# Will this change to a Trainium2 kernel pass its check?

The kernel runs 4 model parts in a row (deberta, fastc, griffin, zamba) on the 8 cores of one Trainium2 chip. It is written with Tile and Bass and kept as a source tree under src/, which a build step joins into one file. The check builds it, runs it in the instruction-level simulator with the race detector on, and compares the outputs with a reference. The source before the change passes.

## The change

~~~diff
--- a/src/common/arena.py
+++ b/src/common/arena.py
@@ -21,7 +21,7 @@
         self.pe, self.act, self.dve, self.pool = (tc.alloc_semaphore("count_" + n) for n in ("pe", "act", "dve", "pool"))
         for name in ("scored", "topped", "exped", "turned", "copied0", "copied1", "mixed", "upped", "acted"):
             setattr(self, name, tc.alloc_semaphore(name))
-        self.got = [tc.alloc_semaphore(f"got{i}") for i in range(8)]
+        self.got = [tc.alloc_semaphore(f"got{i}") for i in range(14)]
     def place(self, name, shape, dtype, offset):
         size = 4 if dtype == F32 else 2
         width = size
--- a/src/common/heads.py
+++ b/src/common/heads.py
@@ -11,9 +11,10 @@
     turned = lambda h: k.bank16(4 + h % 2)[:, 0 : B * T].rearrange("p (c t) -> p c t", t=T)
     def score(h):
         m, at = h // 2, E * (h % 2)
+        mine = keys[h // per]
         for half in range(2):
             r = slice(4 * half, 4 * half + 4)
-            mm = nc.tensor.matmul(psum(h)[:, r, :], lhsT=qT[at : at + E, m, :], rhs=keys[at : at + E, r, m, :], start=True, stop=True)
+            mm = nc.tensor.matmul(psum(h)[:, r, :], lhsT=qT[at : at + E, m, :], rhs=mine[at : at + E, r, m % (per // 2), :], start=True, stop=True)
         mm.then_inc(k.scored, 1)
     def maximum(h):
         top = st[0:T, h : h + 1]
@@ -43,7 +44,7 @@
         out = k.bank(6 + h // per)[0:T, (h % per) * E : (h % per) * E + E]
         nc.tensor.wait_ge((k.copied0, k.copied1)[h % 2], q // 2 + h // 2 + 1)
         for c in range(B):
-            mm = nc.tensor.matmul(out, lhsT=pt[h % 2][:, c, :], rhs=values[:, c, h * E : h * E + E], start=c == 0, stop=c == B - 1)
+            mm = nc.tensor.matmul(out, lhsT=pt[h % 2][:, c, :], rhs=values[h // per][:, c, h % per * E : h % per * E + E], start=c == 0, stop=c == B - 1)
         mm.then_inc(k.mixed, 1)
     nc.scalar.preload_act_table(ACT.Exp)
     score(0)
--- a/src/deberta/attention.py
+++ b/src/deberta/attention.py
@@ -14,7 +14,7 @@
         if h in (3, 6, 9):
             k.nc.vector.wait_ge(k.got[4 + h // 3], 48)
         return k[f"pos{h // 3}"][0:T, h % 3, :]
-    heads.attend(k, 0, H, k["keys"], k["values"], k["qT"], pair("p"), pair("pt"), pair("s"), pos, T, between)
+    heads.attend(k, 0, H, pair("keys"), pair("values"), k["qT"], pair("p"), pair("pt"), pair("s"), pos, T, between)
     for i, (lo, w) in enumerate(HALVES):
         begin_rows(k, k.bank(i)[0:T, 0:w], k["x16"][0:T, lo : lo + w], k["row_bo"][:, lo : lo + w], k["ident"])
     n = heads.scale(k, counts[-1], 0, H, 1, k["mix"], T)
--- a/src/deberta/plan.py
+++ b/src/deberta/plan.py
@@ -1,7 +1,7 @@
 from src.common.arena import BF, F32, GA, GB, LAST, WORK
 from src.deberta.config import C, D, FF, OWN, T
 def place(k):
-    k.place_all(GA, [("keys", (128, 8, C, OWN), BF), ("values", (128, C, D), BF)])
+    k.place_all(GA, [*[(f"keys{i}", (128, 8, C // 2, OWN), BF) for i in range(2)], *[(f"values{i}", (128, C, D // 2), BF) for i in range(2)]])
     k.place_all(GB, [(f"pos{j}", (128, 3, D), BF) for j in range(4)] + [(n, (1, D), BF) for n in ("row_bo", "row_bdown", "row_gm", "row_bm")])
     k.place_all(LAST, [("stat", (128, 64), F32), ("y0", (128, D), BF), ("vrows", (128, 128), BF), ("vrows1", (128, 128), BF), ("vrows2", (128, 128), BF)])
     end = k.place_all(WORK, OWN_TENSORS)
@@ -10,8 +10,8 @@
 OWN_TENSORS = [
     ("x16", (128, D), BF),
     ("xT", (128, C, T), BF),
-    ("keys_own", (128, C, OWN), BF),
-    ("values_own", (128, D), BF),
+    *[(f"keys_own{i}", (128, C // 2, OWN), BF) for i in range(2)],
+    *[(f"values_own{i}", (128, D // 2), BF) for i in range(2)],
     ("qT", (128, C, T), BF),
     ("s0", (128, D), F32),
     ("s1", (128, D), F32),
@@ -27,7 +27,7 @@
     ("wide_bm", (128, D), F32),
     ("hidT", (128, FF // 128, T), BF),
 ]
-MAIN = "x16 qT s0 s1 p0 p1 pt0 pt1 mix mixT norm x1T wide_gm wide_bm row_gm row_bm row_bo row_bdown hidT keys values pos0 pos1 pos2 pos3 y0"
+MAIN = "x16 qT s0 s1 p0 p1 pt0 pt1 mix mixT norm x1T wide_gm wide_bm row_gm row_bm row_bo row_bdown hidT keys0 keys1 values0 values1 pos0 pos1 pos2 pos3 y0"
 def loads(ins):
     w = lambda n: ins["deberta_w_" + n]
     out = [[("", 0, D, w(n)[:, :])] for n in ("k", "q", "v", "o")]
--- a/src/deberta/qkv.py
+++ b/src/deberta/qkv.py
@@ -18,53 +18,52 @@
     nc.vector.wait_ge(k.pe, p + 2)
     nc.vector.tensor_copy(out=k["cols0"][:, 0:VECTORS], in_=cols).then_inc(k.dve, 1)
     return p + 2, a, v + 2, g
-def by_feature(k, w, lo, n, bank):
-    nc, out = k.nc, []
+def by_feature(k, w, half, lo, n, bank):
+    ps = k.bank(bank)[:, 0 : 3 * n].rearrange("p (m t) -> p m t", t=n)
+    for m in range(3):
+        for c in range(C):
+            f = (3 * half + m) * 128
+            mm = k.nc.tensor.matmul(ps[:, m, :], lhsT=w[:, c, f : f + 128], rhs=k["xT"][:, c, lo : lo + n], start=c == 0, stop=c == C - 1)
+    mm.then_inc(k.pe, 1)
+    return ps
+def half_ready(k, load, half):
+    k.nc.tensor.wait_ge(k.got[8 + 2 * load + half], 16)
+def load(k, ws, load, half, src):
+    f = slice(384 * half, 384 * half + 384)
+    dst = ws.view(FIRST + load, C, D)[:, :, f]
+    k.nc.sync.dma_start(out=dst, in_=src[:, f].rearrange("(c p) n -> p c n", p=128)).then_inc(k.got[8 + 2 * load + half], 16)
+def keys_queries(k, n, ws, done):
+    p, a, v, g = n
+    nc, b8 = k.nc, k["stat"][:, 56:62]
+    nc.tensor.wait_ge(k.dve, v - 1)
+    nc.vector.wait_ge(k.dve, v)
+    nc.vector.tensor_scalar(out=b8, in0=k["cols0"][:, 6:12], scalar1=0.125, scalar2=None, op0=ALU.mult).then_inc(k.dve, 1)
+    nc.vector.wait_ge(k.dve, v + 1)
     for half in range(2):
-        ps = k.bank(bank + half)[:, 0 : 3 * n].rearrange("p (m t) -> p m t", t=n)
-        for m in range(3):
-            for c in range(C):
-                f = (3 * half + m) * 128
-                mm = nc.tensor.matmul(ps[:, m, :], lhsT=w[:, c, f : f + 128], rhs=k["xT"][:, c, lo : lo + n], start=c == 0, stop=c == C - 1)
-        mm.then_inc(k.pe, 1)
-        out.append(ps)
-    return out
-def keys(k, n, ws, done):
-    p, a, v, g = n
-    nc = k.nc
-    nc.tensor.wait_ge(k.dve, v - 1)
-    nc.tensor.wait_ge(ws.sem[WK], 16)
-    nc.vector.wait_ge(k.dve, v)
-    for half, ps in enumerate(by_feature(k, ws.view(FIRST + WK, C, D), EDGE, OWN, 0)):
         m = slice(3 * half, 3 * half + 3)
+        half_ready(k, WK, half)
+        ps = by_feature(k, ws.view(FIRST + WK, C, D), half, EDGE, OWN, half)
         bias = k["cols0"][:, m].unsqueeze(2).to_broadcast([128, 3, OWN])
-        nc.vector.wait_ge(k.pe, p + half + 1)
-        nc.vector.tensor_tensor(out=k["keys_own"][:, m, :], in0=ps, in1=bias, op=ALU.add).then_inc(k.dve, 1)
-    done[(k.dve, v + 2)] = [k["keys_own"][:]]
-    return p + 2, a, v + 2, g
+        nc.vector.wait_ge(k.pe, p + 2 * half + 1)
+        nc.vector.tensor_tensor(out=k[f"keys_own{half}"][:], in0=ps, in1=bias, op=ALU.add).then_inc(k.dve, 1)
+        done[(k.dve, v + 2 * half + 2)] = [k[f"keys_own{half}"][:]]
+        half_ready(k, WQ, half)
+        ps = by_feature(k, ws.view(FIRST + WQ, C, D), half, 0, T, 4 + half)
+        bias = b8[:, m].unsqueeze(2).to_broadcast([128, 3, T])
+        nc.vector.wait_ge(k.pe, p + 2 * half + 2)
+        nc.vector.scalar_tensor_tensor(out=k["qT"][:, m, :], in0=ps[:, :, ::-1], scalar=0.125, in1=bias, op0=ALU.mult, op1=ALU.add).then_inc(k.dve, 1)
+    return p + 4, a, v + 5, g
 def values(k, n, ws, done):
     p, a, v, g = n
     nc, w = k.nc, ws.view(FIRST + WV, C, D)
-    nc.tensor.wait_ge(ws.sem[WV], 16)
-    for i, (lo, width) in enumerate(((0, 512), (512, 256))):
-        ps = k.bank(2 + i)[0:OWN, 0:width]
+    for half in range(2):
+        f, ps = slice(384 * half, 384 * half + 384), k.bank(2 + half)[0:OWN, 0:384]
+        half_ready(k, WV, half)
         for c in range(C):
-            mm = nc.tensor.matmul(ps, lhsT=k["xT"][:, c, EDGE : EDGE + OWN], rhs=w[:, c, lo : lo + width], start=c == 0, stop=c == C - 1)
+            mm = nc.tensor.matmul(ps, lhsT=k["xT"][:, c, EDGE : EDGE + OWN], rhs=w[:, c, f], start=c == 0, stop=c == C - 1)
         mm.then_inc(k.pe, 1)
-        nc.scalar.wait_ge(k.pe, p + 1 + i)
-        nc.scalar.copy(out=k["values_own"][0:OWN, lo : lo + width], in_=ps).then_inc(k.act, 1)
-    done[(k.act, a + 2)] = [k["values_own"][:]]
+        nc.scalar.wait_ge(k.pe, p + 1 + half)
+        nc.scalar.copy(out=k[f"values_own{half}"][0:OWN, :], in_=ps).then_inc(k.act, 1)
+        done[(k.act, a + 1 + half)] = [k[f"values_own{half}"][:]]
     return p + 2, a + 2, v, g
-def queries(k, n, ws):
-    p, a, v, g = n
-    nc, b8 = k.nc, k["stat"][:, 56:62]
-    nc.vector.tensor_scalar(out=b8, in0=k["cols0"][:, 6:12], scalar1=0.125, scalar2=None, op0=ALU.mult).then_inc(k.dve, 1)
-    nc.vector.wait_ge(k.dve, v + 1)
-    nc.tensor.wait_ge(ws.sem[WQ], 16)
-    for half, ps in enumerate(by_feature(k, ws.view(FIRST + WQ, C, D), 0, T, 4)):
-        m = slice(3 * half, 3 * half + 3)
-        nc.vector.wait_ge(k.pe, p + half + 1)
-        bias = b8[:, m].unsqueeze(2).to_broadcast([128, 3, T])
-        nc.vector.scalar_tensor_tensor(out=k["qT"][:, m, :], in0=ps[:, :, ::-1], scalar=0.125, in1=bias, op0=ALU.mult, op1=ALU.add).then_inc(k.dve, 1)
-    return p + 2, a, v + 3, g
 
--- a/src/fastc/attention.py
+++ b/src/fastc/attention.py
@@ -11,7 +11,7 @@
             counts.append(heads.scale(k, counts[-1], BEFORE, H, 0, k["fmix"], T))
         if h == 6:
             counts.append(heads.turn_back(k, counts[-1], H, 0, k["fmix"], k["fmixT"], k["ident"], bias, T))
-    heads.attend(k, BEFORE, H, k["f_keys"], k["f_values"], k["f_qT"], pair("f_p"), pair("f_pt"), None, None, T, between)
+    heads.attend(k, BEFORE, H, pair("f_keys"), pair("f_values"), k["f_qT"], pair("f_p"), pair("f_pt"), None, None, T, between)
     norm.begin_rows(k, k.bank(0)[0:T, :], k["fx"][0:T, :], row(k, "b_o"), k["ident"])
     n = norm.spread(k, counts[-1], k["wide_g"][0:T, :], row(k, "g_out"), 2)
     n = norm.spread(k, n, k["wide_b"][0:T, :], row(k, "b_out"), 3)
--- a/src/fastc/plan.py
+++ b/src/fastc/plan.py
@@ -3,7 +3,7 @@
 def place(k):
     k.place_all(LAST + 2560, [("rope", (128, 4, T), F32), ("rot", (128, 128), BF), ("fropein", (128, 2, 32), BF), ("frope4", (128, 2, 4, 32), BF)])
     k.place("f_rows", (128, 2, D), BF, LAST + 5248)
-    k.place_all(GB, [("f_keys", (128, 8, C, OWN), BF), ("f_values", (128, BLOCKS, D), BF), ("f_diag", (128, TAPS * C, 128), BF)])
+    k.place_all(GB, [*[(f"f_keys{i}", (128, 8, C // 2, OWN), BF) for i in range(2)], *[(f"f_values{i}", (128, BLOCKS, D // 2), BF) for i in range(2)], ("f_diag", (128, TAPS * C, 128), BF)])
     k.place("y1", (128, D), BF, LAST + 5248)
     end = k.place_all(WORK, OWN_TENSORS)
     assert end <= LAST, end - WORK
@@ -33,7 +33,7 @@
 ]
 PREPARED = "vrows1 vrows2 fropein frope4 cols1 cols2 rope rot"
 FIRST_PART = "y0 fx fnorm fhT fhid fraw ft1 ft2 f_qT f_diag f_rows cols1 rope rot"
-ATTENTION = "fx f_qT fmix fmixT wide_g wide_b f_p0 f_p1 f_pt0 f_pt1 f_keys f_values f_rows cols1"
+ATTENTION = "fx f_qT fmix fmixT wide_g wide_b f_p0 f_p1 f_pt0 f_pt1 f_keys0 f_keys1 f_values0 f_values1 f_rows cols1"
 REST = "fx ftmp fnorm fhT fhid fu fu2 fsig wide_g wide_b y1 f_diag f_rows edge cols1"
 def row(k, name):
     i = ROWS.index(name)
--- a/src/griffin/mlp.py
+++ b/src/griffin/mlp.py
@@ -58,7 +58,6 @@
     nc.scalar.wait_ge(k.pe, p + 2)
     nc.scalar.copy(out=k[f"y2rows{t}"][:], in_=rows.rearrange("p (j f) -> p j f", f=128)).then_inc(k.act, 1)
     done[(k.act, a + 1)] = [k[f"y2rows{t}"][:]]
-    done.setdefault((k.dve, v + 1), []).append(y2T[:])
-    done.setdefault((k.pe, p + 2), []).append(y2T[:])
+    done[(k.dve, v + 1)] = [y2T[:]]
     return p + 2, a + 1, v + 1, g
 
--- a/src/schedule.py
+++ b/src/schedule.py
@@ -31,7 +31,7 @@
 from src.zamba import order as z_order
 from src.zamba import outproj as z_outproj
 from src.zamba import plan as z_plan
-LANDING = ["keys", "values", "f_keys", "f_values", "g_h", "g_x1", *(f"g_{x}{t}{i}" for x in "us" for t in "ab" for i in range(2)), "g_x20", "g_x21", "g_ss80", "g_ss81"]
+LANDING = ["keys0", "keys1", "values0", "values1", "f_keys0", "f_keys1", "f_values0", "f_values1", "g_h", "g_x1", *(f"g_{x}{t}{i}" for x in "us" for t in "ab" for i in range(2)), "g_x20", "g_x21", "g_ss80", "g_ss81"]
 LANDING += [*(f"g_hid{t}{m}" for t in range(2) for m in range(3)), "z_x", *(f"z_v{h}" for h in range(4)), "z_ss"]
 def run(tc, ins, outs, stack):
     k = Kit(tc, ins, outs, stack)
@@ -50,22 +50,26 @@
 def deberta(k, ws):
     nc, loads = k.nc, d_plan.loads(k.ins)
     with section(k, "d_keys") as done:
-        ws.load(0, loads[0], done)
-        ws.load(1, loads[1], done)
+        w = [k.ins["deberta_w_" + name] for name in "kqv"]
+        for half in range(2):
+            for i in range(2):
+                d_qkv.load(k, ws, i, half, w[i])
         k.pid_act, k.pid_sp = nc.scalar.partition_id(), nc.sync.partition_id()
         d_load.load_rows(k, done)
         d_load.load_bias(k, 0)
         done[(k.got[4], 48)] = [k["pos0"][:]]
-        ws.load(2, loads[2], done)
+        for half in range(2):
+            d_qkv.load(k, ws, 2, half, w[2])
         n = build_consts(k)
         n = d_qkv.turn_x(k, n)
-        n = d_qkv.keys(k, n, ws, done)
-        n = d_qkv.queries(k, n, ws)
+        n = d_qkv.keys_queries(k, n, ws, done)
         n = d_qkv.values(k, n, ws, done)
         f_load.load_small(k, done)
         close(k, done, n, "ident twice rev ones ones32 half cols0 stat x16 xT qT vrows vrows2 w0 w1 w2 banks0 banks1 banks2 banks3")
-    gather(k, k["keys"][:], k["keys_own"][:], "R p m t -> S p R m t")
-    gather(k, k["values"][:], k["values_own"][0:96, :], "R (c i) f -> S (R i) c f", c=6)
+    for half in range(2):
+        gather(k, k[f"keys{half}"][:], k[f"keys_own{half}"][:], "R p m t -> S p R m t")
+    for half in range(2):
+        gather(k, k[f"values{half}"][:], k[f"values_own{half}"][0:96, :], "R (c i) f -> S (R i) c f", c=6)
     with section(k, "d_main") as done:
         nc.sync.wait_ge(k.scored, 1)
         for j in range(1, 4):
@@ -99,10 +103,9 @@
         names = " cols2 g_c g_diaga g_diagb z_heads z_headf z_eps z_skip z_tri z_diag ident twice ones half stat w0 w1 w2 w3 w4 w5"
         close(k, done, n, f_plan.FIRST_PART + names + " banks0 banks1 banks2 banks3")
     hold(k, past_deberta)
-    keys = send(k, k["f_keys"][:], k["f_keys_own"][:], "R p m t -> S p R m t")
-    values = send(k, k["f_values"][:], k["f_values_own"][0:96, :], "R (c i) f -> S (R i) c f", c=6)
-    receive(k, keys)
-    receive(k, values)
+    keys = [send(k, k[f"f_keys{half}"][:], k["f_keys_own"][:, 2 * half : 2 * half + 2, :], "R p m t -> S p R m t") for half in range(2)]
+    values = [send(k, k[f"f_values{half}"][:], k["f_values_own"][0:96, 256 * half : 256 * half + 256], "R (c i) f -> S (R i) c f", c=6) for half in range(2)]
+    receive_all(k, keys + values)
     z_loads = z_plan.loads(k)
     with section(k, "f_attention") as done:
         n = f_attention.attend(k, (0, 0, 0, 0), ws)
@@ -181,16 +184,17 @@
     with section(k, "g_out1") as done:
         n = g_outproj.project(k, start, 1, ws, done)
         close(k, done, n, "g_sa1 g_sb1 g_x1 g_x2T1 g_sq ones w0 banks0")
-        n = z_fold.fold_in(k, n, ws, z_fold.Z)
-        close(k, done, n, "cols2 w7 w8")
+        n = z_fold.scale(k, n, ws, z_fold.Z)
+        close(k, done, n, "cols2 w8")
     with section(k, "g_down0") as done:
         n = g_mlp.down(k, start, 0, ws, done)
         close(k, done, n, "g_hid00 g_hid01 g_hid02 g_x2T0 ident w3 banks2 banks3")
     receive_all(k, [send(k, k["z_x"][:], k["y2T0"][:], "R p t -> S p R t")], hold=True)
     with section(k, "z_fold") as done:
         n = z_fold.fold_in(k, start, ws, z_fold.PG)
+        n = z_fold.add(k, n, ws, z_fold.Z)
         nc.scalar.preload_act_table_set("natural_log_exp_and_others")
-        close(k, done, n, "cols2 w4")
+        close(k, done, n, "cols2 w4 w7 w8")
     receive_all(k, sums(1) + rows(0))
     return hid, rows
 def zamba(k, ws, later):
--- a/src/zamba/fold.py
+++ b/src/zamba/fold.py
@@ -11,16 +11,24 @@
         return k["z_wdt"][:, step - 32, :], k["z_wdt"][:, step - 24, :], step - 32
     load, c = (WU, step - 16) if step in U else (WZ, step - 24)
     return ws.view(FIRST + load, 8, CH)[:, c, :], ws.view(FIRST + load + 1, 8, CH)[:, c, :], c
-def fold_in(k, n, ws, steps):
+def scale(k, n, ws, steps):
     p, a, v, g = n
-    nc = k.nc
+    for step in steps:
+        _, hi, c = pair(k, ws, step)
+        at = COLS["g_a"] + c + 8
+        k.nc.scalar.activation(out=hi, in_=hi, func=ACT.Copy, scale=k["cols2"][:, at : at + 1]).then_inc(k.act, 1)
+    return p, a + len(steps), v, g
+def add(k, n, ws, steps, scaled=None):
+    p, a, v, g = n
     for i, step in enumerate(steps):
         lo, hi, c = pair(k, ws, step)
         at = COLS["g_a"] + c
-        nc.scalar.activation(out=hi, in_=hi, func=ACT.Copy, scale=k["cols2"][:, at + 8 : at + 9]).then_inc(k.act, 1)
-        nc.vector.wait_ge(k.act, a + i + 1)
-        nc.vector.scalar_tensor_tensor(out=lo, in0=lo, scalar=k["cols2"][:, at : at + 1], in1=hi, op0=ALU.mult, op1=ALU.add).then_inc(k.dve, 1)
-    return p, a + len(steps), v + len(steps), g
+        if scaled is not None:
+            k.nc.vector.wait_ge(k.act, scaled + i + 1)
+        k.nc.vector.scalar_tensor_tensor(out=lo, in0=lo, scalar=k["cols2"][:, at : at + 1], in1=hi, op0=ALU.mult, op1=ALU.add).then_inc(k.dve, 1)
+    return p, a, v + len(steps), g
+def fold_in(k, n, ws, steps):
+    return add(k, scale(k, n, ws, steps), ws, steps, n[1])
 ORDER = [4 * r + h for h in range(4) for r in range(8)]
 def fold_out(k, n, ws):
     p, a, v, g = n
~~~

## Review

Nothing has been printed beyond the diff. The diff rewrites the d_keys section, the gathers, the f_keys sends and the g_out1 and z_fold sections, which src/schedule.py holds in its hunks. Which order do these sections run in, which waits do close and hold take there, and which tiles does each section list?

~~~text
$ cat -n src/schedule.py | sed -n '34,113p'
34	LANDING = ["keys", "values", "f_keys", "f_values", "g_h", "g_x1", *(f"g_{x}{t}{i}" for x in "us" for t in "ab" for i in range(2)), "g_x20", "g_x21", "g_ss80", "g_ss81"]
35	LANDING += [*(f"g_hid{t}{m}" for t in range(2) for m in range(3)), "z_x", *(f"z_v{h}" for h in range(4)), "z_ss"]
36	def run(tc, ins, outs, stack):
37	    k = Kit(tc, ins, outs, stack)
38	    place_consts(k)
39	    ws = Stream(k)
40	    d_plan.place(k)
41	    f_plan.place(k)
42	    g_plan.place(k)
43	    z_plan.place(k)
44	    for i in range(4):
45	        k.t[f"y{i}all"] = k.nc.dram_tensor(f"y{i}all", list(outs[i].shape), BF, addr_space="Shared")
46	    stack.enter_context(tc.manual_schedule())
47	    with exchange.open_exchange(k, [k[n] for n in (*LANDING, *(f"y{i}all" for i in range(4)))]):
48	        fastc(k, ws, deberta(k, ws))
49	        zamba(k, ws, griffin(k, ws))
50	def deberta(k, ws):
51	    nc, loads = k.nc, d_plan.loads(k.ins)
52	    with section(k, "d_keys") as done:
53	        ws.load(0, loads[0], done)
54	        ws.load(1, loads[1], done)
55	        k.pid_act, k.pid_sp = nc.scalar.partition_id(), nc.sync.partition_id()
56	        d_load.load_rows(k, done)
57	        d_load.load_bias(k, 0)
58	        done[(k.got[4], 48)] = [k["pos0"][:]]
59	        ws.load(2, loads[2], done)
60	        n = build_consts(k)
61	        n = d_qkv.turn_x(k, n)
62	        n = d_qkv.keys(k, n, ws, done)
63	        n = d_qkv.queries(k, n, ws)
64	        n = d_qkv.values(k, n, ws, done)
65	        f_load.load_small(k, done)
66	        close(k, done, n, "ident twice rev ones ones32 half cols0 stat x16 xT qT vrows vrows2 w0 w1 w2 banks0 banks1 banks2 banks3")
67	    gather(k, k["keys"][:], k["keys_own"][:], "R p m t -> S p R m t")
68	    gather(k, k["values"][:], k["values_own"][0:96, :], "R (c i) f -> S (R i) c f", c=6)
69	    with section(k, "d_main") as done:
70	        nc.sync.wait_ge(k.scored, 1)
71	        for j in range(1, 4):
72	            d_load.load_bias(k, j)
73	        for i in range(3, 8):
74	            ws.load(i, loads[i], done)
75	        load_rows(k, k["vrows2"], g_load.rows(k) + z_load.rows(k), k.got[1])
76	        z_load.load_small(k, k.got[3])
77	        done[(k.got[3], 16 * 4)] = [k["z_wdt"][:], k["z_heads"][:]]
78	        for i in range(8, 12):
79	            ws.load(i, loads[i], done)
80	        n = d_attention.attend(k, (0, 0, 0, 0))
81	        n = d_ffn.project(k, n, ws)
82	        f_plan.load_behind_deberta(k, ws, done, n)
83	        n = d_ffn.normed(k, n)
84	        n = f_load.turn_small(k, n)
85	        n = d_ffn.ffn(k, n, ws)
86	        close(k, done, n, d_plan.MAIN + " " + f_plan.PREPARED + " ident rev ones half cols0 stat banks0 banks1 banks2 banks3")
87	    return signal(k, [k[name] for name in "pos0 pos1 pos2 pos3 row_bo row_bdown row_gm row_bm".split()])
88	def fastc(k, ws, past_deberta):
89	    nc = k.nc
90	    with section(k, "f_first") as done:
91	        n = f_ffn.first_norm(k, (0, 0, 0, 0))
92	        n = f_ffn.half_step(k, n, 24, ws, "f1", F1UP, F1DOWN, k["y0"])
93	        n = f_load.diagonals(k, n)
94	        n = z_load.constants(k, n)
95	        n = g_load.diagonals(k, n)
96	        n = g_load.constants(k, n)
97	        n = f_ffn.normed(k, n, 6, True, "a")
98	        n = f_qkv.qkv(k, n, ws, done)
99	        names = " cols2 g_c g_diaga g_diagb z_heads z_headf z_eps z_skip z_tri z_diag ident twice ones half stat w0 w1 w2 w3 w4 w5"
100	        close(k, done, n, f_plan.FIRST_PART + names + " banks0 banks1 banks2 banks3")
101	    hold(k, past_deberta)
102	    keys = send(k, k["f_keys"][:], k["f_keys_own"][:], "R p m t -> S p R m t")
103	    values = send(k, k["f_values"][:], k["f_values_own"][0:96, :], "R (c i) f -> S (R i) c f", c=6)
104	    receive(k, keys)
105	    receive(k, values)
106	    z_loads = z_plan.loads(k)
107	    with section(k, "f_attention") as done:
108	        n = f_attention.attend(k, (0, 0, 0, 0), ws)
109	        nc.sync.wait_ge(k.scored, 13)
110	        f_plan.load_rest(k, ws, done)
111	        for i, parts in enumerate(g_plan.loads(k.ins)):
112	            ws.load(24 + i, parts, done)
113	        ws.load(28, z_loads[0], done)
~~~

The first question is answered in part: d_keys, the two gathers, d_main, f_first, hold, the f_ sends and f_attention follow in that order at lines 52-113; what close and hold wait on is not shown there. The diff drops ws.load for loads 0, 1 and 2, together with their done argument. Which semaphore, slot and done entry did Stream.load handle, and who else counts on them, in src/common/stream.py, named by Stream?

~~~text
$ cat -n src/common/stream.py | sed -n '1,60p'
1	from src.common.arena import BF, RING, SLOT, SLOTS
2	class Stream:
3	    def __init__(self, k):
4	        self.k = k
5	        self.sem = [k.tc.alloc_semaphore(f"weights{i}") for i in range(SLOTS)]
6	        self.slots = [k.place(f"w{i}", (128, SLOT // 2), BF, RING + SLOT * i) for i in range(SLOTS)]
7	    def view(self, i, chunks, width):
8	        return self.slots[i % SLOTS][:, 0 : chunks * width].rearrange("p (c n) -> p c n", n=width)
9	    def load(self, i, parts, done, before=0):
10	        nc, sem, slot, count = self.k.nc, self.sem[i % SLOTS], self.slots[i % SLOTS], before
11	        for kind, at, pitch, src in parts:
12	            if kind == "b":
13	                pieces = [(slot[:, at : at + src.shape[2]], src)]
14	            else:
15	                src = src.rearrange("c p n -> p c n") if kind == "a" else src.rearrange("(c p) n -> p c n", p=128)
16	                start = at // pitch * pitch
17	                dst = slot[:, start : start + src.shape[1] * pitch].rearrange("p (c n) -> p c n", n=pitch)
18	                pieces = [(dst[:, :, at - start : at - start + src.shape[2]], src)]
19	            for out, piece in pieces:
20	                nc.sync.dma_start(out=out, in_=piece).then_inc(sem, 16)
21	                count += 16
22	        done.pop((sem, before), None)
23	        done[(sem, count)] = [slot[:]]
24	        return count
~~~

The sections of src/schedule.py lines 52-113 rest on section, close and the done table, whose bodies lines 34-113 did not show. The diff gives done entries keyed by semaphore and count, one per half. What do section and close do with the table, with the names and with the semaphores at the end, in src/common/section.py?

~~~text
$ cat -n src/common/section.py | sed -n '1,60p'
1	from contextlib import contextmanager
2	@contextmanager
3	def section(k, name):
4	    done = {}
5	    with k.tc.tile_critical(name=name, done=done):
6	        yield done
7	def close(k, done, n, names):
8	    tensors = [k[name] for name in names.split()]
9	    for sem, count in zip((k.pe, k.act, k.dve, k.pool), n):
10	        if count:
11	            done.setdefault((sem, count), []).extend(t[:] for t in tensors)
~~~

Stream.load lines 20-23 increment the slot semaphore and put the slot into done, while close lines 10-11 add names only under the four engine counts, so got[8] to got[13] enter no done key in the diff. What does tile_critical do with done and with semaphores that are in no key, and in which file of lib/concourse does it lie?

~~~text
$ grep -rnE 'tile_critical|manual_schedule|def .*critical|done\b.*(sem|keys|items)' lib/concourse
(library or docs, not printed)
~~~

The diff uses got[8 + 2 * load + half] for loads 0 to 2, takes away the waits on ws.sem in src/deberta/qkv.py, and puts half tiles in place of keys and values. Which other lines of src increment or wait on a got semaphore or a slot semaphore, and do any of them reach indices 8 to 13?

~~~text
$ grep -rnE 'got\[|\.sem\b|\.got\b|got,|SLOTS|FIRST =|FIRST,|alloc_semaphore' src
src/griffin/config.py:11:FIRST = 24
src/griffin/plan.py:2:from src.griffin.config import A, B, CH, FF, FIRST, GU, KC, M, N, PART, TAPS, UD
src/deberta/config.py:10:FIRST = 0
src/deberta/attention.py:15:            k.nc.vector.wait_ge(k.got[4 + h // 3], 48)
src/deberta/ffn.py:5:from src.deberta.config import C, D, DOWN, EPS, FF, FIRST, HALVES, T, UP, WO
src/deberta/ffn.py:11:    k.nc.tensor.wait_ge(ws.sem[WO], 16)
src/deberta/ffn.py:27:            k.nc.tensor.wait_ge(ws.sem[UP + h // C], 16)
src/deberta/ffn.py:31:            k.nc.tensor.wait_ge(ws.sem[DOWN + h // C], 16)
src/deberta/ffn.py:35:    k.nc.tensor.wait_ge(k.got[1], 96 + 16 * 23)
src/deberta/load.py:11:        nc.scalar.dma_start(out=k["x16"][row : row + n, :], in_=x[bass.ds(first, n), :]).then_inc(k.got[0], 16)
src/deberta/load.py:14:        nc.scalar.dma_start(out=k["vrows"][at : at + src.shape[0], :], in_=src).then_inc(k.got[1], 16)
src/deberta/load.py:16:        nc.scalar.dma_start(out=k[name][:], in_=k.ins["deberta_" + src].rearrange("(o f) -> o f", o=1)).then_inc(k.got[3], 16)
src/deberta/load.py:17:    done[(k.got[3], 16 * len(ROWS))] = [k[name][:] for name, _ in ROWS]
src/deberta/load.py:23:        nc.sync.dma_start(out=k[f"pos{j}"][T - row - n : T - row, :, :], in_=src).then_inc(k.got[4 + j], 16)
src/deberta/qkv.py:2:from src.deberta.config import C, D, EDGE, FIRST, OWN, T, WK, WQ, WV
src/deberta/qkv.py:10:    nc.tensor.wait_ge(k.got[0], 48)
src/deberta/qkv.py:16:    nc.tensor.wait_ge(k.got[1], 96)
src/deberta/qkv.py:36:    nc.tensor.wait_ge(ws.sem[WK], 16)
src/deberta/qkv.py:48:    nc.tensor.wait_ge(ws.sem[WV], 16)
src/deberta/qkv.py:63:    nc.tensor.wait_ge(ws.sem[WQ], 16)
src/schedule.py:58:        done[(k.got[4], 48)] = [k["pos0"][:]]
src/schedule.py:75:        load_rows(k, k["vrows2"], g_load.rows(k) + z_load.rows(k), k.got[1])
src/schedule.py:76:        z_load.load_small(k, k.got[3])
src/schedule.py:77:        done[(k.got[3], 16 * 4)] = [k["z_wdt"][:], k["z_heads"][:]]
src/common/arena.py:6:SLOTS = 12
src/common/arena.py:8:CONST = RING + SLOT * SLOTS
src/common/arena.py:21:        self.pe, self.act, self.dve, self.pool = (tc.alloc_semaphore("count_" + n) for n in ("pe", "act", "dve", "pool"))
src/common/arena.py:23:            setattr(self, name, tc.alloc_semaphore(name))
src/common/arena.py:24:        self.got = [tc.alloc_semaphore(f"got{i}") for i in range(8)]
src/common/stream.py:1:from src.common.arena import BF, RING, SLOT, SLOTS
src/common/stream.py:5:        self.sem = [k.tc.alloc_semaphore(f"weights{i}") for i in range(SLOTS)]
src/common/stream.py:6:        self.slots = [k.place(f"w{i}", (128, SLOT // 2), BF, RING + SLOT * i) for i in range(SLOTS)]
src/common/stream.py:8:        return self.slots[i % SLOTS][:, 0 : chunks * width].rearrange("p (c n) -> p c n", n=width)
src/common/stream.py:10:        nc, sem, slot, count = self.k.nc, self.sem[i % SLOTS], self.slots[i % SLOTS], before
src/fastc/config.py:11:FIRST = 12
src/fastc/plan.py:2:from src.fastc.config import BLOCKS, C, D, FF, FIRST, OWN, ROWS, T, TAPS
src/fastc/conv.py:3:from src.fastc.config import C, COLS, D, EDGE, EPS, FIRST, OWN, PW1, PW2, T, TAPS
src/fastc/attention.py:3:from src.fastc.config import C, COLS, D, FIRST, H, T, VO
src/fastc/ffn.py:3:from src.fastc.config import C, COLS, D, EPS, FF, FIRST, T
src/fastc/load.py:12:    load = lambda out, src: nc.scalar.dma_start(out=out, in_=src).then_inc(k.got[2], 16)
(46 lines in all)
~~~

The grep in lib pointed to lib/concourse/tile_rust.pyi line 849 for tile_critical; in src, indices of got above 7 stand in no printed line. The count 96 + 16 * 23 on got[1] at src/deberta/ffn.py:35 spans sections, while got[3] is counted anew at src/schedule.py:77. What does tile_critical promise about resetting semaphores and about done keys?

~~~text
$ cat -n lib/concourse/tile_rust.pyi | sed -n '847,925p'
(library or docs, not printed)
~~~

Stream.load line 22 pops a key (sem, before), and src/schedule.py line 82 calls f_plan.load_behind_deberta, which comes after slots 0 to 2 of deberta (FIRST = 0, SLOTS = 12, fastc FIRST = 12). Which counts does load_behind_deberta wait on before it refills slots, and does it use the counts of loads 0 to 2 that the diff no longer makes?

~~~text
$ cat -n src/fastc/plan.py | sed -n '1,75p'
1	from src.common.arena import BF, F32, GB, LAST, WORK
2	from src.fastc.config import BLOCKS, C, D, FF, FIRST, OWN, ROWS, T, TAPS
3	def place(k):
4	    k.place_all(LAST + 2560, [("rope", (128, 4, T), F32), ("rot", (128, 128), BF), ("fropein", (128, 2, 32), BF), ("frope4", (128, 2, 4, 32), BF)])
5	    k.place("f_rows", (128, 2, D), BF, LAST + 5248)
6	    k.place_all(GB, [("f_keys", (128, 8, C, OWN), BF), ("f_values", (128, BLOCKS, D), BF), ("f_diag", (128, TAPS * C, 128), BF)])
7	    k.place("y1", (128, D), BF, LAST + 5248)
8	    end = k.place_all(WORK, OWN_TENSORS)
9	    assert end <= LAST, end - WORK
10	OWN_TENSORS = [
11	    ("fx", (128, D), BF),
12	    ("ftmp", (128, D), F32),
13	    ("fnorm", (128, D), BF),
14	    ("fhT", (128, C, T), BF),
15	    ("fhid", (128, FF // 128, T), BF),
16	    ("fraw", (128, 2, C, T), BF),
17	    ("ft1", (128, C, T), F32),
18	    ("ft2", (128, C, T), F32),
19	    ("f_qT", (128, C, T), BF),
20	    ("f_keys_own", (128, C, OWN), BF),
21	    ("f_values_own", (128, D), BF),
22	    ("fu", (128, C, T), BF),
23	    ("fu2", (128, C, T), BF),
24	    ("fsig", (128, C, T), F32),
25	    ("fmix", (128, D), BF),
26	    ("fmixT", (128, C, T), BF),
27	    ("wide_g", (128, D), F32),
28	    ("wide_b", (128, D), F32),
29	    ("f_p0", (128, 768), BF),
30	    ("f_p1", (128, 768), BF),
31	    ("f_pt0", (128, BLOCKS, T), BF),
32	    ("f_pt1", (128, BLOCKS, T), BF),
33	]
34	PREPARED = "vrows1 vrows2 fropein frope4 cols1 cols2 rope rot"
35	FIRST_PART = "y0 fx fnorm fhT fhid fraw ft1 ft2 f_qT f_diag f_rows cols1 rope rot"
36	ATTENTION = "fx f_qT fmix fmixT wide_g wide_b f_p0 f_p1 f_pt0 f_pt1 f_keys f_values f_rows cols1"
37	REST = "fx ftmp fnorm fhT fhid fu fu2 fsig wide_g wide_b y1 f_diag f_rows edge cols1"
38	def row(k, name):
39	    i = ROWS.index(name)
40	    at = 32 * (i % 3)
41	    return k["f_rows"][at : at + 1, i // 3, :]
42	def loads(ins):
43	    w = lambda n: ins["fastc_w_" + n]
44	    n = C * D
45	    out = [[("", 0, 1024, w("f1up")[:, 1024 * j : 1024 * j + 1024])] for j in range(2)]
46	    out += [[("", 0, D, w("f1down")[1024 * j : 1024 * j + 1024, :])] for j in range(2)]
47	    out += [[("", 0, D, w("q")[:, :]), ("", n, D, w("k")[:, :])], [("", 0, D, w("v")[:, :]), ("", n, D, w("o")[:, :])]]
48	    out += [[("", 0, 1024, w("pw1")[:, :])], [("", 0, D, w("pw2")[:, :])]]
49	    out += [[("", 0, 1024, w("f2up")[:, 1024 * j : 1024 * j + 1024])] for j in range(2)]
50	    out += [[("", 0, D, w("f2down")[1024 * j : 1024 * j + 1024, :])] for j in range(2)]
51	    return out
52	def load_behind_deberta(k, ws, done, n):
53	    nc, parts = k.nc, loads(k.ins)
54	    for i in range(3):
55	        ws.load(FIRST + i, parts[i], done)
56	    nc.sync.wait_ge(k.pe, n[0])
57	    ws.load(FIRST + 3, parts[3], done, 16)
58	    for j in range(2):
59	        nc.sync.wait_ge(k.upped, 6 * j + 6)
60	        ws.load(FIRST + 4 + j, parts[4 + j], done, 16)
61	def load_rest(k, ws, done):
62	    for i, part in enumerate(loads(k.ins)[6:]):
63	        ws.load(FIRST + 6 + i, part, done)
~~~

load_behind_deberta waits on pe and upped and passes 0 or 16 only for loads of its own section, so no count of loads 0 to 2 is used; the stub at 849 gave only a signature, so resets and done keys stay open. The diff splits the fold of Z over g_out1 and z_fold and drops the (pe, p+2) key of y2T. Who uses w7, w8 and y2T between and after those sections?

~~~text
$ cat -n src/schedule.py | sed -n '158,237p'
158	        n = g_gates.recur(k, n, 0, done)
159	        nc.sync.wait_ge(k.pe, 1)
160	        z_loads = z_plan.loads(k)
161	        for i in range(3, 5):
162	            ws.load(28 + i, z_loads[i], done)
163	        close(k, done, n, gate_names(0) + " g_traila g_trailb g_sidea g_sideb banks0")
164	        n = g_gates.gates(k, n, 1, ws)
165	        close(k, done, n, gate_names(1) + " w1 g_c banks1 banks2")
166	    receive_all(k, trail_sides(0))
167	    with section(k, "g_out0") as done:
168	        n = g_outproj.project(k, start, 0, ws, done)
169	        close(k, done, n, "g_sa0 g_sb0 g_x1 g_x2T0 g_sq ones w0 cols2 banks3")
170	        n = g_gates.recur(k, n, 1, done)
171	        close(k, done, n, " ".join(f"g_{x}1{tile}" for x in ("keep", "ti", "root") for tile in "ab") + " g_traila g_trailb g_sidea g_sideb")
172	    first, second = sums(0), trail_sides(1)
173	    receive_all(k, first, hold=True)
174	    for i in range(2):
175	        gather(k, k[f"y{i}all"][:, :], k[f"y{i}"][4:100, :], "R p f -> S (R p) f")
176	    receive_all(k, second)
177	    with section(k, "g_mlp0") as done:
178	        n = g_mlp.hidden_all(k, start, 0, ws, done)
179	        close(k, done, n, "g_x20 g_ss80 g_rs0 g_gate g_gel g_c ones32 w2 w3 banks0 banks1 banks2 banks3")
180	    receive_all(k, hid(0))
181	    with section(k, "g_out1") as done:
182	        n = g_outproj.project(k, start, 1, ws, done)
183	        close(k, done, n, "g_sa1 g_sb1 g_x1 g_x2T1 g_sq ones w0 banks0")
184	        n = z_fold.fold_in(k, n, ws, z_fold.Z)
185	        close(k, done, n, "cols2 w7 w8")
186	    with section(k, "g_down0") as done:
187	        n = g_mlp.down(k, start, 0, ws, done)
188	        close(k, done, n, "g_hid00 g_hid01 g_hid02 g_x2T0 ident w3 banks2 banks3")
189	    receive_all(k, [send(k, k["z_x"][:], k["y2T0"][:], "R p t -> S p R t")], hold=True)
190	    with section(k, "z_fold") as done:
191	        n = z_fold.fold_in(k, start, ws, z_fold.PG)
192	        nc.scalar.preload_act_table_set("natural_log_exp_and_others")
193	        close(k, done, n, "cols2 w4")
194	    receive_all(k, sums(1) + rows(0))
195	    return hid, rows
196	def zamba(k, ws, later):
197	    hid, rows = later
198	    nc, z_loads = k.nc, z_plan.loads(k)
199	    with section(k, "z_mix") as done:
200	        nc.sync.wait_ge(k.pe, 1)
201	        for i in range(5, 7):
202	            ws.load(28 + i, z_loads[i], done)
203	        n = z_order.run(k, ws, done)
204	        names = "z_x z_sq z_rs z_gate z_tmp z_up z_val z_put z_get z_link z_fade z_m z_ssown z_s z_diag z_tri z_skip z_headf z_eps z_wdt ones"
205	        close(k, done, n, names + " w4 w5 w7 banks0 banks1 banks2 banks3")
206	    for h in range(4):
207	        gather(k, k[f"z_v{h}"][:], k[f"z_own{h}"][:], "R p t -> S p R t")
208	    receive_all(k, [send(k, k["z_ss"][:], k["z_ssown"][:], "R p i -> S p R i")], hold=True)
209	    mine = k["y2all"][0:256, bass.ds((k.pid_sp % 4) * 256, 256)].rearrange("(j p) n -> p j n", p=128)
210	    nc.sync.dma_start(out=k["z_res"][:], in_=mine)
211	    for i in range(2):
212	        store(k, i, slice(0, 768))
213	    store(k, 2, slice(0, 256))
214	    with section(k, "g_mlp1") as done:
215	        n = g_mlp.hidden_all(k, (0, 0, 0, 0), 1, ws, done)
216	        close(k, done, n, "g_x21 g_ss81 g_rs1 g_gate g_gel g_c ones32 w2 w3 banks0 banks1 banks2 banks3")
217	    receive_all(k, hid(1))
218	    with section(k, "z_out") as done:
219	        n = z_fold.fold_out(k, (0, 0, 0, 0), ws)
220	        n = z_outproj.project(k, n, ws, done)
221	        close(k, done, n, "z_v0 z_v1 z_v2 z_v3 z_ss z_s z_res half cols2 w9 w10 banks0 banks1")
222	    y3 = [send(k, k["y3all"][128 * j : 128 * j + 128, :], k[f"y3{j}"][:], "R p n -> S p (R n)") for j in range(2)]
223	    with section(k, "g_down1") as done:
224	        n = g_mlp.down(k, (0, 0, 0, 0), 1, ws, done)
225	        close(k, done, n, "g_hid10 g_hid11 g_hid12 g_x2T1 ident w3 banks2 banks3")
226	    receive_all(k, y3 + rows(1))
227	    for j in range(2):
228	        store(k, 3, slice(128 * j, 128 * j + 128))
229	    store(k, 2, slice(256, 512))
230	def store(k, i, rows):
231	    half = k.outs[i].shape[1] // 2
232	    for f in (slice(0, half), slice(half, 2 * half)):
233	        k.nc.sync.dma_start(out=k.outs[i][rows, f], in_=k[f"y{i}all"][rows, f], cond=(8 - k.pid_sp) // 8)
~~~

Lines 183-205 show w7 read next by z_mix, after z_fold, with nothing on w7 or w8 in g_down0's printed lines; y2T0 stays out of the close names at line 188 and is sent at line 189. Where do y2T0 and y2T1 lie, which tiles may share their bytes, what is per in heads, and where are send, gather, hold and receive defined?

~~~text
$ grep -rnE 'y2T|y2rows|place_all\(|per =|def (send|gather|receive|hold|signal|receive_all|place_all|place|bank|bank16|fold_in)\b|fold_in\(|^(GA|GB|LAST|WORK|RING|CONST|SLOT) =|LANDING|"(y2h|z_own)|start = ' src
src/griffin/mlp.py:51:    y2T, rows = k[f"y2T{t}"], k.bank16(4 + t)[:, 0:M]
src/griffin/mlp.py:53:    nc.vector.tensor_tensor(out=y2T[:], in0=ps, in1=k[f"g_x2T{t}"][:], op=ALU.add).then_inc(k.dve, 1)
src/griffin/mlp.py:56:        mm = nc.tensor.transpose(rows[:, j * 128 : j * 128 + 128], y2T[:, j * 128 : j * 128 + 128], k["ident"][:])
src/griffin/mlp.py:59:    nc.scalar.copy(out=k[f"y2rows{t}"][:], in_=rows.rearrange("p (j f) -> p j f", f=128)).then_inc(k.act, 1)
src/griffin/mlp.py:60:    done[(k.act, a + 1)] = [k[f"y2rows{t}"][:]]
src/griffin/mlp.py:61:    done.setdefault((k.dve, v + 1), []).append(y2T[:])
src/griffin/mlp.py:62:    done.setdefault((k.pe, p + 2), []).append(y2T[:])
src/griffin/plan.py:3:def place(k):
src/griffin/plan.py:5:    k.place_all(GA, [("g_h", (128, 8, 4, PART), BF), *branches("s", 0), *branches("s", 1), ("g_x1", (128, 8, PART), BF)])
src/griffin/plan.py:6:    k.place_all(GB, [*branches("u", 0), *branches("u", 1)])
src/griffin/plan.py:7:    k.place_all(GB, [t for i in range(2) for t in ((f"g_x2{i}", (128, 8, M), BF), (f"g_ss8{i}", (8, M), F32))])
src/griffin/plan.py:8:    k.place_all(GB + 10240, [(f"g_hid0{m}", (128, 8, M), BF) for m in range(3)])
src/griffin/plan.py:9:    k.place_all(GA, [(f"g_hid1{m}", (128, 8, M), BF) for m in range(3)])
src/griffin/plan.py:10:    top = k.place_all(WORK + 34304, [("g_diaga", (128, TAPS, A), BF), ("g_diagb", (128, TAPS, B), BF), ("g_hs", (128, 4, PART), BF), ("g_xs", (128, 8, PART), BF), ("g_c", (128, 16), F32)])
src/griffin/plan.py:12:    end = k.place_all(WORK, OWN_TENSORS)
src/griffin/plan.py:14:    k.place_all(WORK, MLP_TENSORS)
src/griffin/plan.py:16:    k.place_all(LAST - 2048, [t for i in range(2) for t in ((f"y2T{i}", (128, M), BF), (f"y2rows{i}", (128, 2, 128), BF))])
src/griffin/load.py:43:def fold_in(k, n, ws):
src/deberta/plan.py:3:def place(k):
src/deberta/plan.py:4:    k.place_all(GA, [("keys", (128, 8, C, OWN), BF), ("values", (128, C, D), BF)])
src/deberta/plan.py:5:    k.place_all(GB, [(f"pos{j}", (128, 3, D), BF) for j in range(4)] + [(n, (1, D), BF) for n in ("row_bo", "row_bdown", "row_gm", "row_bm")])
src/deberta/plan.py:6:    k.place_all(LAST, [("stat", (128, 64), F32), ("y0", (128, D), BF), ("vrows", (128, 128), BF), ("vrows1", (128, 128), BF), ("vrows2", (128, 128), BF)])
src/deberta/plan.py:7:    end = k.place_all(WORK, OWN_TENSORS)
src/schedule.py:34:LANDING = ["keys", "values", "f_keys", "f_values", "g_h", "g_x1", *(f"g_{x}{t}{i}" for x in "us" for t in "ab" for i in range(2)), "g_x20", "g_x21", "g_ss80", "g_ss81"]
src/schedule.py:35:LANDING += [*(f"g_hid{t}{m}" for t in range(2) for m in range(3)), "z_x", *(f"z_v{h}" for h in range(4)), "z_ss"]
src/schedule.py:47:    with exchange.open_exchange(k, [k[n] for n in (*LANDING, *(f"y{i}all" for i in range(4)))]):
src/schedule.py:133:    nc, halves, start = k.nc, range(2), (0, 0, 0, 0)
src/schedule.py:135:        n = g_load.fold_in(k, start, ws)
src/schedule.py:141:        n = z_fold.fold_in(k, n, ws, (*z_fold.U, *z_fold.DT))
src/schedule.py:154:    rows = lambda t: [send(k, k["y2all"][256 * t : 256 * t + 256, :], k[f"y2rows{t}"][:], "R p j f -> S (j p) (R f)")]
src/schedule.py:184:        n = z_fold.fold_in(k, n, ws, z_fold.Z)
src/schedule.py:189:    receive_all(k, [send(k, k["z_x"][:], k["y2T0"][:], "R p t -> S p R t")], hold=True)
src/schedule.py:191:        n = z_fold.fold_in(k, start, ws, z_fold.PG)
src/schedule.py:207:        gather(k, k[f"z_v{h}"][:], k[f"z_own{h}"][:], "R p t -> S p R t")
src/common/arena.py:5:SLOT = 9216
src/common/arena.py:7:RING = 0
src/common/arena.py:8:CONST = RING + SLOT * SLOTS
src/common/arena.py:9:GA = CONST + 4096
src/common/arena.py:10:GB = GA + 24576
src/common/arena.py:11:WORK = GB + 24576
(71 lines in all)
~~~

The y2T and y2rows tiles are placed from LAST - 2048 on by src/griffin/plan.py:16, but the zamba placements, per and the exchange functions lay past the 40 lines shown. From the same names of the diff: how is per set in heads, do the old names keys, values, keys_own and values_own survive elsewhere, which zamba tiles reach LAST - 2048, and which banks does turn_x read?

~~~text
$ grep -rnE '\bper = |\["(f_)?(keys|values|keys_own|values_own)"\]|place(_all)?\(.*z_|zamba_?[A-Z]*TENSORS|^def (send|gather|receive|receive_all|hold|signal|open_exchange|pair)\b|cols = |rows = k\.|alloc_semaphore|assert .*(LAST|WORK)|"z_(own|x|sq|ssown|put)|(keys|values|queries|fold_in|by_feature)\(k' src
src/griffin/plan.py:11:    assert top <= LAST, top - WORK
src/griffin/plan.py:13:    assert end <= WORK + 31744, end - WORK
src/griffin/load.py:43:def fold_in(k, n, ws):
src/deberta/plan.py:8:    assert end <= LAST, end - WORK
src/deberta/attention.py:17:    heads.attend(k, 0, H, k["keys"], k["values"], k["qT"], pair("p"), pair("pt"), pair("s"), pos, T, between)
src/deberta/qkv.py:8:    ps, cols = k.bank16(7)[:, 0 : C * T], k.bank16(6)[:, 0:VECTORS]
src/deberta/qkv.py:21:def by_feature(k, w, lo, n, bank):
src/deberta/qkv.py:32:def keys(k, n, ws, done):
src/deberta/qkv.py:38:    for half, ps in enumerate(by_feature(k, ws.view(FIRST + WK, C, D), EDGE, OWN, 0)):
src/deberta/qkv.py:42:        nc.vector.tensor_tensor(out=k["keys_own"][:, m, :], in0=ps, in1=bias, op=ALU.add).then_inc(k.dve, 1)
src/deberta/qkv.py:43:    done[(k.dve, v + 2)] = [k["keys_own"][:]]
src/deberta/qkv.py:45:def values(k, n, ws, done):
src/deberta/qkv.py:55:        nc.scalar.copy(out=k["values_own"][0:OWN, lo : lo + width], in_=ps).then_inc(k.act, 1)
src/deberta/qkv.py:56:    done[(k.act, a + 2)] = [k["values_own"][:]]
src/deberta/qkv.py:58:def queries(k, n, ws):
src/deberta/qkv.py:64:    for half, ps in enumerate(by_feature(k, ws.view(FIRST + WQ, C, D), 0, T, 4)):
src/schedule.py:35:LANDING += [*(f"g_hid{t}{m}" for t in range(2) for m in range(3)), "z_x", *(f"z_v{h}" for h in range(4)), "z_ss"]
src/schedule.py:62:        n = d_qkv.keys(k, n, ws, done)
src/schedule.py:63:        n = d_qkv.queries(k, n, ws)
src/schedule.py:64:        n = d_qkv.values(k, n, ws, done)
src/schedule.py:67:    gather(k, k["keys"][:], k["keys_own"][:], "R p m t -> S p R m t")
src/schedule.py:68:    gather(k, k["values"][:], k["values_own"][0:96, :], "R (c i) f -> S (R i) c f", c=6)
src/schedule.py:102:    keys = send(k, k["f_keys"][:], k["f_keys_own"][:], "R p m t -> S p R m t")
src/schedule.py:103:    values = send(k, k["f_values"][:], k["f_values_own"][0:96, :], "R (c i) f -> S (R i) c f", c=6)
src/schedule.py:135:        n = g_load.fold_in(k, start, ws)
src/schedule.py:141:        n = z_fold.fold_in(k, n, ws, (*z_fold.U, *z_fold.DT))
src/schedule.py:184:        n = z_fold.fold_in(k, n, ws, z_fold.Z)
src/schedule.py:189:    receive_all(k, [send(k, k["z_x"][:], k["y2T0"][:], "R p t -> S p R t")], hold=True)
src/schedule.py:191:        n = z_fold.fold_in(k, start, ws, z_fold.PG)
src/schedule.py:204:        names = "z_x z_sq z_rs z_gate z_tmp z_up z_val z_put z_get z_link z_fade z_m z_ssown z_s z_diag z_tri z_skip z_headf z_eps z_wdt ones"
src/schedule.py:207:        gather(k, k[f"z_v{h}"][:], k[f"z_own{h}"][:], "R p t -> S p R t")
src/schedule.py:208:    receive_all(k, [send(k, k["z_ss"][:], k["z_ssown"][:], "R p i -> S p R i")], hold=True)
src/common/arena.py:21:        self.pe, self.act, self.dve, self.pool = (tc.alloc_semaphore("count_" + n) for n in ("pe", "act", "dve", "pool"))
src/common/arena.py:23:            setattr(self, name, tc.alloc_semaphore(name))
src/common/arena.py:24:        self.got = [tc.alloc_semaphore(f"got{i}") for i in range(8)]
src/common/stream.py:5:        self.sem = [k.tc.alloc_semaphore(f"weights{i}") for i in range(SLOTS)]
src/common/exchange.py:5:def open_exchange(k, landing):
src/common/exchange.py:12:def send(k, dst, src, pattern, **sizes):
src/common/exchange.py:15:def receive(k, ticket, hold=False):
src/common/exchange.py:18:def receive_all(k, tickets, hold=False):
(84 lines in all)
~~~

The zamba placements fell outside the printed 40 lines, and per did not appear; turn_x uses banks 7 and 6, apart from 0, 1, 4, 5, 2 and 3 of the projections, and src/common/exchange.py:5-18 defines send and the receives. Following heads.attend and send in the diff: how is per derived, and what do tickets, landing tiles and hold order?

~~~text
$ grep -rnE '\bper\b|ticket|landing|\bdst\b|\bhold\b|yield|signal|def attend|def gather|wait_ge\(k\.(scored|mixed|copied)' src/common
src/common/section.py:6:        yield done
src/common/stream.py:17:                dst = slot[:, start : start + src.shape[1] * pitch].rearrange("p (c n) -> p c n", n=pitch)
src/common/stream.py:18:                pieces = [(dst[:, :, at - start : at - start + src.shape[2]], src)]
src/common/exchange.py:5:def open_exchange(k, landing):
src/common/exchange.py:6:    with k.tc.collective(replica_groups=ALL, shared_outs=[t[:] for t in landing], sems=TRANSFERS) as cc:
src/common/exchange.py:8:        yield
src/common/exchange.py:12:def send(k, dst, src, pattern, **sizes):
src/common/exchange.py:14:    return sem, k.cc.remote_dma_broadcast_einops(dst, src, remote_sem=sem, repeat=pattern, sizes=sizes or None), dst
src/common/exchange.py:15:def receive(k, ticket, hold=False):
src/common/exchange.py:16:    sem, n, dst = ticket
src/common/exchange.py:17:    k.cc.wait_inc(sem, n, acquire=[dst], block_collective=hold)
src/common/exchange.py:18:def receive_all(k, tickets, hold=False):
src/common/exchange.py:19:    for ticket in tickets:
src/common/exchange.py:20:        receive(k, ticket, hold)
src/common/exchange.py:21:def signal(k, release):
src/common/exchange.py:24:def hold(k, ticket):
src/common/exchange.py:25:    k.cc.wait_inc(*ticket, block_collective=True)
src/common/exchange.py:26:def gather(k, dst, src, pattern, **sizes):
src/common/exchange.py:27:    receive(k, send(k, dst, src, pattern, **sizes))
src/common/exchange.py:28:def scatter(k, dst, src, pattern):
src/common/exchange.py:30:    n = k.cc.remote_dma_broadcast_einops(dst, src, remote_sem=sem, rearrange=pattern)
src/common/exchange.py:31:    k.cc.wait_inc(sem, n, acquire=[dst])
src/common/heads.py:7:def attend(k, q, heads, keys, values, qT, p, pt, neg, pos, T, between):
src/common/heads.py:9:    per = heads // 2
src/common/heads.py:20:        nc.vector.wait_ge(k.scored, q + h + 1)
src/common/heads.py:43:        out = k.bank(6 + h // per)[0:T, (h % per) * E : (h % per) * E + E]
src/common/heads.py:74:    nc, st, per = k.nc, k["stat"], heads // 2
src/common/heads.py:76:    at = per * i
src/common/heads.py:77:    nc.vector.wait_ge(k.exped, q + at + per)
src/common/heads.py:78:    nc.vector.reciprocal(out=st[0:T, 40 + at : 40 + at + per], in_=st[0:T, 16 + at : 16 + at + per]).then_inc(k.dve, 1)
src/common/heads.py:79:    nc.vector.wait_ge(k.mixed, q + at + per)
src/common/heads.py:81:    wide = st[0:T, 40 + at : 40 + at + per].unsqueeze(2).to_broadcast([T, per, E])
src/common/heads.py:82:    nc.vector.tensor_tensor(out=by_head(mix[0:T, at * E : (at + per) * E]), in0=by_head(k.bank(6 + i)[0:T, 0 : per * E]), in1=wide, op=ALU.mult).then_inc(k.dve, 1)
src/common/heads.py:86:    nc, per = k.nc, heads // 4
src/common/heads.py:87:    ps = k.bank16(6 + i)[:, 0 : per * T].rearrange("p (m t) -> p m t", t=T)
src/common/heads.py:88:    m = slice(per * i, per * i + per)
src/common/heads.py:90:    for j in range(per):
src/common/heads.py:91:        mm = nc.tensor.transpose(ps[:, j, :], mix[0:T, (per * i + j) * 128 : (per * i + j) * 128 + 128], turn[0:T, 0:T])
src/common/heads.py:94:    nc.vector.tensor_tensor(out=mixT[:, m, :], in0=ps, in1=bias[:, m].unsqueeze(2).to_broadcast([128, per, T]), op=ALU.add).then_inc(k.dve, 1)
~~~

per is heads // 2 at src/common/heads.py:9, which is 6 for deberta, so each half tile matches h // per, and the fastc split follows the same rule. send takes its semaphore from a set of size TRANSFERS (exchange.py:6), while the diff adds four sends. How does send pick a semaphore, can two sends in flight share one, and what do signal and hold use?

~~~text
$ cat -n src/common/exchange.py | sed -n '1,31p'
1	from contextlib import contextmanager
2	ALL = [list(range(8))]
3	TRANSFERS = 48
4	@contextmanager
5	def open_exchange(k, landing):
6	    with k.tc.collective(replica_groups=ALL, shared_outs=[t[:] for t in landing], sems=TRANSFERS) as cc:
7	        k.cc, k.sent = cc, 0
8	        yield
9	def next_sem(k):
10	    k.sent += 1
11	    return k.cc.sems[k.sent - 1]
12	def send(k, dst, src, pattern, **sizes):
13	    sem = next_sem(k)
14	    return sem, k.cc.remote_dma_broadcast_einops(dst, src, remote_sem=sem, repeat=pattern, sizes=sizes or None), dst
15	def receive(k, ticket, hold=False):
16	    sem, n, dst = ticket
17	    k.cc.wait_inc(sem, n, acquire=[dst], block_collective=hold)
18	def receive_all(k, tickets, hold=False):
19	    for ticket in tickets:
20	        receive(k, ticket, hold)
21	def signal(k, release):
22	    sem = next_sem(k)
23	    return sem, k.cc.remote_sem_update_broadcast(sem, release=[t[:] for t in release]).ins.remote_sem_inc()
24	def hold(k, ticket):
25	    k.cc.wait_inc(*ticket, block_collective=True)
26	def gather(k, dst, src, pattern, **sizes):
27	    receive(k, send(k, dst, src, pattern, **sizes))
28	def scatter(k, dst, src, pattern):
29	    sem = next_sem(k)
30	    n = k.cc.remote_dma_broadcast_einops(dst, src, remote_sem=sem, rearrange=pattern)
31	    k.cc.wait_inc(sem, n, acquire=[dst])
~~~

send takes a fresh semaphore by index from 48 (exchange.py:9-14), so split transfers share no count. Open: the number of sends, since parts of src/schedule.py stayed unread; the zamba placement at LAST - 2048; what Tile does with done. Does the changed kernel pass the build, the race detector and the comparison?

## Verdict

1. Loads: the Stream.load done keys (stream.py:22-23) go. got[8 + 2 * load + half] has one increment and one PE wait for each half; printed uses of got stop at 7. d_keys still closes w0, w1, w2 under the engine counts (schedule.py:66), PE having waited on all six halves. load_behind_deberta counts from 0 in its own section (plan.py:54-60).
2. Projections: PE makes K0, Q0, K1, Q1 at p+1 to p+4; DVE makes b8, K0, Q0, K1, Q1 at v+1 to v+5. Waits and done keys match. Banks 0, 1, 4, 5, then 2, 3, stand apart from turn_x's 6 and 7 (qkv.py:8).
3. Heads: per = heads // 2 (heads.py:9), so h // per picks the matching half tile.
4. Transfers: four more sends, each with its own semaphore (exchange.py:9-14). Open: whether the total exceeds 48; likely not.
5. Fold: scale changes w8 on ACT and g_out1 then closes w8; add in z_fold reads w7 and w8, and z_fold closes both before z_mix (schedule.py:199-205). Tile likely orders this across sections.
6. Weightiest: y2T loses its PE key. The printed later use of y2T0 is a send, a read after the DVE write. Open: a zamba tile at LAST - 2048 (griffin/plan.py:16); z_mix likely follows PE through banks2 and banks3 (schedule.py:188, 205). Likely passes.

Forecast: passes.

## The check

~~~text
tile_stack_deberta_fastc_griffin_zamba.py: 41 modules, 1924 lines
Relative error of output 0 in the simulator: 3.781e-03
Relative error of output 1 in the simulator: 5.708e-03
Relative error of output 2 in the simulator: 8.386e-03
Relative error of output 3 in the simulator: 9.517e-03
1 passed
~~~

## What the pass rests on

The check printed 1 passed, with relative errors from 3.781e-03 to 9.517e-03, so the answer is passes; the output does not say why. The half loads of the diff leave the slot semaphores, and half_ready is what PE waits on instead. Which of the half_ready waits in the changed src/deberta/qkv.py, if any, has no other wait after its load and before its matmuls?

~~~text
$ cat -n src/deberta/qkv.py | sed -n '1,70p'
1	from concourse import mybir
2	from src.deberta.config import C, D, EDGE, FIRST, OWN, T, WK, WQ, WV
3	ALU = mybir.AluOpType
4	VECTORS = 54
5	def turn_x(k, n):
6	    p, a, v, g = n
7	    nc = k.nc
8	    ps, cols = k.bank16(7)[:, 0 : C * T], k.bank16(6)[:, 0:VECTORS]
9	    nc.tensor.wait_ge(k.pool, g)
10	    nc.tensor.wait_ge(k.got[0], 48)
11	    for c in range(C):
12	        mm = nc.tensor.transpose(ps[:, c * T : c * T + T], k["x16"][0:T, c * 128 : c * 128 + 128], k["ident"][0:T, 0:T])
13	    mm.then_inc(k.pe, 1)
14	    nc.vector.wait_ge(k.pe, p + 1)
15	    nc.vector.tensor_copy(out=k["xT"][:], in_=ps.rearrange("p (c t) -> p c t", t=T)).then_inc(k.dve, 1)
16	    nc.tensor.wait_ge(k.got[1], 96)
17	    nc.tensor.transpose(cols, k["vrows"][0:VECTORS, :], k["ident"][0:VECTORS, 0:VECTORS]).then_inc(k.pe, 1)
18	    nc.vector.wait_ge(k.pe, p + 2)
19	    nc.vector.tensor_copy(out=k["cols0"][:, 0:VECTORS], in_=cols).then_inc(k.dve, 1)
20	    return p + 2, a, v + 2, g
21	def by_feature(k, w, half, lo, n, bank):
22	    ps = k.bank(bank)[:, 0 : 3 * n].rearrange("p (m t) -> p m t", t=n)
23	    for m in range(3):
24	        for c in range(C):
25	            f = (3 * half + m) * 128
26	            mm = k.nc.tensor.matmul(ps[:, m, :], lhsT=w[:, c, f : f + 128], rhs=k["xT"][:, c, lo : lo + n], start=c == 0, stop=c == C - 1)
27	    mm.then_inc(k.pe, 1)
28	    return ps
29	def half_ready(k, load, half):
30	    k.nc.tensor.wait_ge(k.got[8 + 2 * load + half], 16)
31	def load(k, ws, load, half, src):
32	    f = slice(384 * half, 384 * half + 384)
33	    dst = ws.view(FIRST + load, C, D)[:, :, f]
34	    k.nc.sync.dma_start(out=dst, in_=src[:, f].rearrange("(c p) n -> p c n", p=128)).then_inc(k.got[8 + 2 * load + half], 16)
35	def keys_queries(k, n, ws, done):
36	    p, a, v, g = n
37	    nc, b8 = k.nc, k["stat"][:, 56:62]
38	    nc.tensor.wait_ge(k.dve, v - 1)
39	    nc.vector.wait_ge(k.dve, v)
40	    nc.vector.tensor_scalar(out=b8, in0=k["cols0"][:, 6:12], scalar1=0.125, scalar2=None, op0=ALU.mult).then_inc(k.dve, 1)
41	    nc.vector.wait_ge(k.dve, v + 1)
42	    for half in range(2):
43	        m = slice(3 * half, 3 * half + 3)
44	        half_ready(k, WK, half)
45	        ps = by_feature(k, ws.view(FIRST + WK, C, D), half, EDGE, OWN, half)
46	        bias = k["cols0"][:, m].unsqueeze(2).to_broadcast([128, 3, OWN])
47	        nc.vector.wait_ge(k.pe, p + 2 * half + 1)
48	        nc.vector.tensor_tensor(out=k[f"keys_own{half}"][:], in0=ps, in1=bias, op=ALU.add).then_inc(k.dve, 1)
49	        done[(k.dve, v + 2 * half + 2)] = [k[f"keys_own{half}"][:]]
50	        half_ready(k, WQ, half)
51	        ps = by_feature(k, ws.view(FIRST + WQ, C, D), half, 0, T, 4 + half)
52	        bias = b8[:, m].unsqueeze(2).to_broadcast([128, 3, T])
53	        nc.vector.wait_ge(k.pe, p + 2 * half + 2)
54	        nc.vector.scalar_tensor_tensor(out=k["qT"][:, m, :], in0=ps[:, :, ::-1], scalar=0.125, in1=bias, op0=ALU.mult, op1=ALU.add).then_inc(k.dve, 1)
55	    return p + 4, a, v + 5, g
56	def values(k, n, ws, done):
57	    p, a, v, g = n
58	    nc, w = k.nc, ws.view(FIRST + WV, C, D)
59	    for half in range(2):
60	        f, ps = slice(384 * half, 384 * half + 384), k.bank(2 + half)[0:OWN, 0:384]
61	        half_ready(k, WV, half)
62	        for c in range(C):
63	            mm = nc.tensor.matmul(ps, lhsT=k["xT"][:, c, EDGE : EDGE + OWN], rhs=w[:, c, f], start=c == 0, stop=c == C - 1)
64	        mm.then_inc(k.pe, 1)
65	        nc.scalar.wait_ge(k.pe, p + 1 + half)
66	        nc.scalar.copy(out=k[f"values_own{half}"][0:OWN, :], in_=ps).then_inc(k.act, 1)
67	        done[(k.act, a + 1 + half)] = [k[f"values_own{half}"][:]]
68	    return p + 2, a + 2, v, g
~~~

In the printed lines the V loads come after bias and rows, and src/deberta/qkv.py:61 is the wait of values between those two loads and the matmuls at line 63; PE itself executes no other wait in lines 56-68. Does the run fail on w2 when line 61 is taken away, and under which name, race or uninitialized read?

The change loads each half of the V weights into w2 with a DMA that increments got[12] or got[13], and no done key names that arrival. Line 61 of src/deberta/qkv.py makes PE wait for the half before the matmuls of line 63 read it; closing w2 under the PE count is safe through the same wait. Without it nothing in values orders the DMA write against the PE read of w2, so the kernel should fail on w2, with a data race or a read of bytes not yet written.

~~~diff
--- a/src/deberta/qkv.py
+++ b/src/deberta/qkv.py
@@ -58,7 +58,6 @@
     nc, w = k.nc, ws.view(FIRST + WV, C, D)
     for half in range(2):
         f, ps = slice(384 * half, 384 * half + 384), k.bank(2 + half)[0:OWN, 0:384]
-        half_ready(k, WV, half)
         for c in range(C):
             mm = nc.tensor.matmul(ps, lhsT=k["xT"][:, c, EDGE : EDGE + OWN], rhs=w[:, c, f], start=c == 0, stop=c == C - 1)
         mm.then_inc(k.pe, 1)
~~~

The build passes, and the simulator stops in d_keys at the matmuls of values on w2: likely a RaceCondition between the sync DMA write and the PE read, or else an uninitialized read of w2.

~~~text
tile_stack_deberta_fastc_griffin_zamba.py: 41 modules, 1923 lines
E   concourse.bass_interp.WorkerFailure: Worker process crashed during simulation: 1 (exit code 1), 2 (exit code 1), 3 (exit code 1), 4 (exit code 1), 5 (exit code 1), 6 (exit code 1), 7 (exit code 1), 8 (exit code 1)
E   Worker 1 raised RuntimeError: Attempt to read data for sbuf tensor timed_kernel/w2_106 (id: 19) accessed memory that's uninitialized [len(self.mem_ids) = 203]
E   caused by RuntimeError: in instruction I-438: OpDebugInfo(OpDebugInfoData { op_name: None, tensorizer_id: None, filename: Some("tile_stack_deberta_fastc_griffin_zamba.py"), lineno: Some(711), bass_funcname: Some("deberta_qkv__values"), kernel_name: Some("test_tile_stack_deberta_fastc_griffin_zamba:timed_kernel"), 
E   (The other workers' errors are in this exception's `raised`, and on stderr.)
1 failed
~~~

## Why

In src/deberta/qkv.py, load sends each half of the K, Q and V weights with its own DMA, which adds 16 to its own semaphore, got[8] to got[13]. half_ready makes PE wait for that 16 before the matmuls read the half, in place of the waits on ws.sem. The changed kernel passed. With line 61 gone, values no longer waited on got[12] and got[13]; all eight workers crashed, and worker 1's printed error is an uninitialized read of w2 in deberta_qkv__values. This run bears out the two V waits together; the runs do not isolate the K and Q waits, the split transfers, the divided fold or the dropped PE key of y2T. In these runs, values held where PE waited for the V weights' arrival in w2 before its matmuls, and failed without that wait.

Read before the verdict: src/schedule.py:34-113, src/common/stream.py:1-60, src/common/section.py:1-60, lib/concourse/tile_rust.pyi:847-925, src/fastc/plan.py:1-75, src/schedule.py:158-237, src/common/exchange.py:1-31.
